# Will this change to a Trainium2 kernel pass its check?

The kernel runs 4 model parts in a row (deberta, fastc, griffin, zamba) on the 8 cores of one Trainium2 chip. It is written with Tile and Bass and kept as a source tree under src/, which a build step joins into one file. The check builds it, runs it in the instruction-level simulator with the race detector on, and compares the outputs with a reference. The source before the change passes.

## The change

~~~diff
--- a/src/common/consts.py
+++ b/src/common/consts.py
@@ -41,6 +41,8 @@
     def core(self):
         core = self.nc.inline_tensor(core_table(), name="core_c")
         return self.table[:], core[bass.ds(self.pid, 1), :].partition_broadcast(P)
+    def turned(self):
+        self.nc.gpsimd.tensor_copy(self.anti[:], self.anti32[:])
     def picks(self):
         dve = self.nc.vector
         for first, count in ((0, 5), (5, 2)):
--- a/src/common/stream.py
+++ b/src/common/stream.py
@@ -25,6 +25,8 @@
         load(g, n, g.loads[n], calm)
 def free(g, n, reader):
     reader.then_inc(g.ring.freed[n % TURNS], 1)
+def sent(g, source):
+    g.nc.sync.clobber_nop([g.nc.sync.lower_ap(source)])
 def arrived(g, first):
     first.then_inc(g.ring.calm, 1)
 def load(g, n, pieces, calm):
--- a/src/deberta/load.py
+++ b/src/deberta/load.py
@@ -1,23 +1,24 @@
 import concourse.bass as bass
 from src.common import stream, window
 from src.common.arena import BF16, P, WEIGHTS, recut
+from src.common.window import ROWS
 from src.deberta.config import E, FC, KC
 from src.deberta.plan import B_A, B_DOWN, B_O, B_UP, G_A, W_DOWN, W_O, W_QKV, W_UP
 RAW = 3 * E * KC
 def first(g):
-    d, small, act = g.deberta, g.sem.small, g.nc.scalar
+    d, act = g.deberta, g.nc.scalar
     d.w_qkv = [g.arena.put(f"raw_{c}", [P, RAW], BF16, WEIGHTS[0] + n * RAW * 2) for n, c in enumerate("qkv")]
     def x(i):
         view = g.ins["deberta_x"][i * 2 * P : (i + 1) * 2 * P, :].rearrange("(i p) f -> p i f", p=P)
-        stream.bring(g, f"de_x{i}", small[4 + i], act, [((d.x0, d.x1, d.x2)[i][:], view)])
-    def w(n, sem):
-        stream.bring(g, f"de_w{n}", sem, act, [(d.w_qkv[n][:], stream.rows_inner(g.ins["deberta_w_" + "qkv"[n]]))])
+        stream.bring(g, f"de_x{i}", g.sem.small[4 + i], act, [((d.x0, d.x1, d.x2)[i][:], view)])
     x(0)
     x(1)
-    w(0, small[2])
+    weights(g, 0, g.nc.sync)
     x(2)
-    w(1, small[3])
-    w(2, g.ring.landed[W_QKV])
+    weights(g, 1, act)
+def weights(g, n, queue):
+    out, sem = g.deberta.w_qkv[n], (g.sem.small[2], g.sem.small[3], g.ring.landed[W_QKV])[n]
+    stream.bring(g, f"de_w{n}", sem, queue, [(out[:], stream.rows_inner(g.ins["deberta_w_" + "qkv"[n]]))])
 def run(g):
     nc, ins, d = g.nc, g.ins, g.deberta
     w = lambda n: ins["deberta_" + n]
@@ -25,22 +26,19 @@
     rows = [(d.rows[i : i + 1, at : at + E], w("b_" + n)[bass.ds(first, E)].unsqueeze(0)) for i, n in enumerate("qkv") for at, first in ((0, odd * P), (E, E))]
     rows += [(d.rows[at : at + k, :], w(n)[:].rearrange("(k p) -> k p", p=P)) for at, n, k in ((G_A, "g_a", KC), (B_A, "b_a", KC), (B_UP, "b_up", FC))]
     stream.bring(g, "de_rows", g.sem.small[0], nc.sync, rows)
-    stream.bring(g, "de_far", g.sem.small[1], nc.sync, [(d.far_a[:], hankel(g, d.far_a, odd * 2, 0)), (d.far_b[:], hankel(g, d.far_b, 1, 384 - 384 * odd))])
-    nc.gpsimd.memset(d.flat[:], 0.0)
-    items = [g.c.core()]
+    stream.bring(g, "de_far", g.sem.small[1], nc.sync, [(d.far_a[:], hankel(g, d.far_a, odd * 2, 0))])
+    weights(g, 2, nc.sync)
+    for t in (d.ka[E:P, :], d.kb[0:E, :], d.mixt[:], d.flat[:]):
+        nc.gpsimd.memset(t, 0.0)
+    items = [(d.far_b[:], hankel(g, d.far_b, 1, 384 - 384 * odd)), g.c.core()]
     items += [(d.xr[at : at + n, :], w("x")[bass.ds(first, n), :]) for first, n, at in window.pieces(g.c.pid)]
     items += [(d.flat[lane : lane + 1, :], w(n)[:].unsqueeze(0)) for n, lane in (("b_o", B_O), ("b_down", B_DOWN))]
     stream.bring(g, "de_small", g.sem.small[7], nc.sync, items)
-    stream.feed(g, W_O, W_UP + 1)
-def clear(g):
-    d = g.deberta
-    for t in (d.ka[E:P, :], d.kb[0:E, :], d.mixt[:]):
-        g.nc.gpsimd.memset(t, 0.0)
-    g.nc.gpsimd.tensor_copy(g.c.anti[:], g.c.anti32[:])
+    stream.feed(g, W_O, W_UP + 2)
 def late(g):
     d = g.deberta
-    stream.feed(g, W_UP + 2, W_UP + 2, 1)
-    items = [(d.wide[:, i, :], g.ins["deberta_" + n][:].unsqueeze(0).partition_broadcast(P)) for i, n in enumerate(("g_a", "b_a", "g_m", "b_m"))]
+    stream.sent(g, d.mixt[:])
+    items = [(d.wide[0:ROWS, i, :], g.ins["deberta_" + n][:].unsqueeze(0).partition_broadcast(ROWS)) for i, n in enumerate(("g_a", "b_a", "g_m", "b_m"))]
     stream.bring(g, "de_wide", g.sem.small[4], g.nc.sync, items)
 def hankel(g, out, row, first):
     far = g.ins["deberta_pos_bias"]
--- a/src/deberta/project.py
+++ b/src/deberta/project.py
@@ -32,15 +32,15 @@
         for i in range(4):
             turn_x(g, i, turned, laid_a, laid_d)
         project(g, 0, Q, (packed, 2), laid_a, laid_d, projected)
+        vectors.turn(g, d.rows, d.cols, COLS, 6, (turned, 5), listed)
         turn_x(g, 4, turned, laid_a, laid_d)
         pack(g, nc.vector, K, packed_d)
         turn_x(g, 5, turned, laid_a, laid_d)
         project(g, 0, K, (packed_d, 2), laid_a, laid_d, projected)
+        finish(g, 0, listed, projected, queried, keyed)
         project(g, 1, Q, (packed, 2), laid_a, laid_d, projected)
-        vectors.turn(g, d.rows, d.cols, COLS, 6, (turned, 7), listed)
         project(g, 1, K, (packed_d, 2), laid_a, laid_d, projected)
-        for j in range(2):
-            finish(g, j, listed, projected, queried, keyed)
+        finish(g, 1, listed, projected, queried, keyed)
         nc.vector.wait_ge(queried, 2)
         nc.vector.tensor_copy(d.qb[:], d.qt[:, bass.ds(g.c.pid_of[nc.vector] % 2 * 384, 384)]).then_inc(queried, 1)
 def pack(g, engine, n, packed):
@@ -57,7 +57,7 @@
     for k in range(KC):
         last = nc.tensor.transpose(bank[:, k, :], (d.x0, d.x1, d.x2)[i // 2][:, i % 2, :].rearrange("p (f k) -> p k f", k=KC)[:, k, :], g.c.eye[:])
     last.then_inc(turned, 1)
-    engine.wait_ge(turned, i + 1)
+    engine.wait_ge(turned, i + 1 + (i >= 4))
     copy(d.xt[:, :, i * P : (i + 1) * P], bank).then_inc(laid, 1)
 def project(g, j, n, packed, laid_a, laid_d, projected):
     pe, d = g.nc.tensor, g.deberta
--- a/src/schedule.py
+++ b/src/schedule.py
@@ -37,7 +37,7 @@
     zamba(g)
 def deberta(g):
     de_project.run(g)
-    de_load.clear(g)
+    g.c.turned()
     fc_load.run(g)
     with Exchange(g.tc, de_sends.heads_outs(g)) as x:
         de_attend.run(g)
@@ -46,9 +46,9 @@
     fc_load.clear(g)
     gr_load.clear(g)
     tables.fetch(g, ACT.Gelu_apprx_tanh)
+    de_load.late(g)
+    stream.feed(g, 5, 11)
     de_mix.run(g)
-    de_load.late(g)
-    stream.feed(g, 5, 11, 1)
     fc_load.prepare(g)
     de_ffn.run(g)
     stream.feed(g, 12, 14)
~~~

## Review

The diff adds stream.sent, a clobber_nop on the sync queue, and feeds without the fourth argument (calm) what two stream.feed calls fed with it. This look is to find how bring, feed, load, calm and arrived in src/common/stream.py work.

~~~text
$ cat -n src/common/stream.py | sed -n '1,70p'
1	from types import SimpleNamespace
2	from src.common.arena import BF16, P, WEIGHTS, recut
3	UNIT = 2048
4	TURNS = 8
5	PLACES = (
6	    (0, 2, ()), (2, 3, ()), (5, 3, ()), (8, 3, ()), (11, 3, ()), (14, 3, ()),
7	    (17, 3, ()), (20, 3, ()), (23, 2, ()), (25, 2, ()), (0, 2, (0,)), (2, 2, (1,)),
8	    (4, 3, (1, 2)), (7, 3, (2, 3)), (10, 1, (3,)), (11, 2, (4,)), (13, 2, (4, 5)), (15, 2, (5,)),
9	    (17, 2, (6,)), (19, 3, (6, 7)), (22, 3, (7, 8)), (0, 3, (10, 11)), (3, 3, (11, 12)), (6, 2, (12, 13)),
10	    (8, 3, (13, 14)), (11, 3, (15, 16)), (14, 3, (16, 17)), (17, 2, (18,)), (19, 2, (19,)), (21, 2, (19, 20)),
11	    (23, 4, (9, 20)), (0, 4, (21, 22)), (4, 2, (22,)), (6, 2, (23,)),
12	)
13	def ring(nc, tc, arena):
14	    put = lambda n, first, units: arena.put(f"load{n}", [P, units * UNIT], BF16, WEIGHTS[0] + first * UNIT * 2)
15	    return SimpleNamespace(
16	        slots=[put(n, first, units) for n, (first, units, _) in enumerate(PLACES)],
17	        landed=[tc.alloc_semaphore(f"landed{i}") for i in range(TURNS)],
18	        freed=[tc.alloc_semaphore(f"freed{i}") for i in range(TURNS)],
19	        calm=tc.alloc_semaphore("calm"),
20	    )
21	def slot(g, n):
22	    return g.ring.slots[n]
23	def feed(g, first, last, calm=0):
24	    for n in range(first, last + 1):
25	        load(g, n, g.loads[n], calm)
26	def free(g, n, reader):
27	    reader.then_inc(g.ring.freed[n % TURNS], 1)
28	def arrived(g, first):
29	    first.then_inc(g.ring.calm, 1)
30	def load(g, n, pieces, calm):
31	    sp, tensor = g.nc.sync, slot(g, n)
32	    landed = g.ring.landed[n % TURNS]
33	    with g.tc.tile_critical(name=f"load{n}", done={(landed, 16 * len(pieces)): [tensor[:]]}):
34	        if calm:
35	            sp.wait_ge(g.ring.calm, calm)
36	        for m in PLACES[n][2]:
37	            sp.wait_ge(g.ring.freed[m % TURNS], m // TURNS + 1)
38	        for first, view, *rest in pieces:
39	            lane, step = rest or (0, view.shape[-1])
40	            out = tensor[lane : lane + view.shape[0], first : first + 1]
41	            runs = [[step, view.shape[1]]] if len(view.shape) == 3 else []
42	            sp.dma_start(out=recut(out, [out.ap[0], *runs, [1, view.shape[-1]]]), in_=view).then_inc(landed, 16)
43	def rows(w, lo, hi):
44	    return w[lo * P : hi * P, :].rearrange("(k p) n -> p k n", p=P)
45	def cols(w, at, n):
46	    return w[:, at : at + n].rearrange("(k p) n -> p k n", p=P)
47	def rows_inner(w):
48	    return w[:, :].rearrange("(p k) n -> p k n", p=P)
49	def bring(g, name, sem, queue, items):
50	    done = {(sem, 16 * len(items)): list({out.tensor.name: g.arena.whole(out) for out, _ in items}.values())}
51	    with g.tc.tile_critical(name=name, done=done):
52	        for out, view in items:
53	            queue.dma_start(out=out, in_=view).then_inc(sem, 16)
~~~

stream.py lines 34-36 show that calm holds the sync queue, and lines 49-53 that bring covers whole tensors through done. This look, from the diff's dropped calm arguments and sent, asks where feed, arrived, free, bring and late are called and where the tiles of the moved loads are placed.

~~~text
$ grep -rnE 'feed\(|arrived\(|stream\.free\(|stream\.bring\(|late\(|\bcalm\b|mixt|far_[ab]\b|d\.wide|"wide"|d\.flat|sem\.small|anti|raw_' src
src/griffin/recur.py:46:                    stream.free(g, W_U + k, last)
src/griffin/recur.py:48:                    stream.arrived(g, last)
src/griffin/mlp.py:46:                    stream.free(g, W_MLP, last)
src/griffin/mlp.py:60:                stream.arrived(g, last)
src/griffin/mlp.py:79:            stream.free(g, W_DOWN, first)
src/griffin/rows.py:57:                    stream.free(g, W_O + k, last)
src/griffin/rows.py:69:            stream.free(g, W_GATE, first)
src/griffin/load.py:24:    stream.bring(g, "gr_small", g.sem.small[2], g.nc.sync, items)
src/deberta/mix.py:13:        (summed, 2): [d.mixr[:], d.w_o[:], d.flat[:], d.xr[:], g.c.pick[:]],
src/deberta/mix.py:34:    bias = lambda out, cols: pe.matmul(out, lhsT=g.c.pick[:, B_O, 0:ROWS], rhs=d.flat[:, cols], start=False, stop=cols is RIGHT)
src/deberta/mix.py:41:                stream.arrived(g, last)
src/deberta/mix.py:44:    stream.free(g, W_O, last)
src/deberta/sends.py:7:    mixt = g.deberta.mixt[:, 0:ROWS]
src/deberta/sends.py:8:    x.scatter(0, recut(mixt, [mixt.ap[0], [OWN, 8], [1, ROWS]]), "R p S a -> S p R a")
src/deberta/plan.py:12:    "far_a": (416, [P, 1408], BF16),
src/deberta/plan.py:13:    "far_b": (3232, [P, 1024], BF16),
src/deberta/plan.py:15:    "wide": (6816, [P, 4, D], BF16),
src/deberta/plan.py:40:    "mixt": (32160, [P, LEFT + T + RIGHT], BF16),
src/deberta/ffn.py:20:        (summed, 1): [g.c.ones[:], d.hid[:], d.hi[:], d.lo[:], d.flat[:], g.c.pick[:], g.c.eye[:], *(w[:] for w in d.w_down)],
src/deberta/ffn.py:24:        (shaped, 4): [d.y[:], d.res[:], d.mv[:], d.wide[:], *arena.held(0)],
src/deberta/ffn.py:37:            last = pe.matmul(out, lhsT=g.c.pick[:, B_DOWN, 0:ROWS], rhs=d.flat[:, cols], start=False, stop=True)
src/deberta/ffn.py:46:        dve.scalar_tensor_tensor(d.res[:, cols], out, mean, d.wide[0:ROWS, 0, cols], ALU.subtract, ALU.mult).then_inc(kept, 1)
src/deberta/ffn.py:48:    dve.scalar_tensor_tensor(d.res[:], d.res[:], root, d.wide[0:ROWS, 1, :], ALU.mult, ALU.add).then_inc(kept, 1)
src/deberta/ffn.py:57:        dve.scalar_tensor_tensor(d.res[:, cols], out, mean, d.wide[0:ROWS, 2, cols], ALU.subtract, ALU.mult).then_inc(shaped, 1)
src/deberta/ffn.py:61:        dve.scalar_tensor_tensor(d.y[:, cols], d.res[:, cols], root, d.wide[0:ROWS, 3, cols], ALU.mult, ALU.add).then_inc(shaped, 1)
src/deberta/attend.py:17:        (scored, TILES): [d.qt[:], d.qb[:], d.ka[:], d.kb[:], d.far_a[:], d.far_b[:], g.c.anti[:]],
src/deberta/attend.py:24:        (stored, 2): [d.mixt[:], *arena.held(6, 7), d.cols[:]],
src/deberta/attend.py:25:        (closed, 2): [d.mixt[:], *arena.held(6, 7), d.cols[:]],
src/deberta/attend.py:64:                    stream.free(g, W_QKV, last)
src/deberta/attend.py:76:    q, k, far = (d.qb, d.kb, d.far_b[:, 256 - P * i :]) if n >= 6 else (d.qt, d.ka, d.far_a[:, 640 - P * i :])
src/deberta/attend.py:82:        pe.matmul(s[:, j, :], lhsT=g.c.anti[:], rhs=far[:, cols], start=True, stop=False)
src/deberta/attend.py:114:        nc.scalar.activation(d.mixt[lanes, LEFT + first * P : LEFT + (first + count) * P], src, ACT.Identity, bias=bias).then_inc(stored, 1)
src/deberta/attend.py:116:        out = d.mixt[lanes, bass.ds(g.c.pid_of[nc.vector] % 2 * 384 + (LEFT + (first - 6) * P), count * P)]
src/deberta/load.py:8:    d, small, act = g.deberta, g.sem.small, g.nc.scalar
src/deberta/load.py:9:    d.w_qkv = [g.arena.put(f"raw_{c}", [P, RAW], BF16, WEIGHTS[0] + n * RAW * 2) for n, c in enumerate("qkv")]
src/deberta/load.py:12:        stream.bring(g, f"de_x{i}", small[4 + i], act, [((d.x0, d.x1, d.x2)[i][:], view)])
src/deberta/load.py:14:        stream.bring(g, f"de_w{n}", sem, act, [(d.w_qkv[n][:], stream.rows_inner(g.ins["deberta_w_" + "qkv"[n]]))])
src/deberta/load.py:27:    stream.bring(g, "de_rows", g.sem.small[0], nc.sync, rows)
src/deberta/load.py:28:    stream.bring(g, "de_far", g.sem.small[1], nc.sync, [(d.far_a[:], hankel(g, d.far_a, odd * 2, 0)), (d.far_b[:], hankel(g, d.far_b, 1, 384 - 384 * odd))])
src/deberta/load.py:29:    nc.gpsimd.memset(d.flat[:], 0.0)
(93 lines in all)
~~~

stream.py gave the feed rules; the callers are still unknown. This look, from the src/schedule.py hunks, asks in what program order late, feed, de_mix.run and the clears stand.

~~~text
$ cat -n src/schedule.py | sed -n '1,80p'
1	from concourse import mybir
2	from src.common import stream, tables
3	from src.common.arena import BF16, WORK
4	from src.common.consts import Consts
5	from src.common.exchange import Exchange
6	from src.common.window import OWN
7	from src.deberta import attend as de_attend, ffn as de_ffn, load as de_load, mix as de_mix, plan as de_plan, project as de_project, sends as de_sends
8	from src.fastc import attend as fc_attend, close as fc_close, conv as fc_conv, half as fc_half, load as fc_load, plan as fc_plan, project as fc_project, sends as fc_sends
9	from src.griffin import enter as gr_enter, load as gr_load, mlp as gr_mlp, plan as gr_plan, recur as gr_recur, rows as gr_rows, sends as gr_sends
10	from src.zamba import close as za_close, enter as za_enter, load as za_load, mix as za_mix, plan as za_plan, sends as za_sends
11	ACT = mybir.ActivationFunctionType
12	def place(g):
13	    g.loads = de_plan.loads(g.ins) | fc_plan.loads(g.ins) | gr_plan.loads(g.ins)
14	    shift = lambda plan, by: {n: (at + by, *rest) for n, (at, *rest) in plan.items()}
15	    fc_at = max(de_plan.END, za_plan.END)
16	    gr_at = fc_at + fc_plan.END
17	    work = gr_at + gr_plan.END
18	    lay = lambda name, consts, at, plan: g.arena.lay(name, shift(consts, at) | shift(plan, work), WORK)
19	    g.deberta = lay("de", de_plan.CONSTS, 0, de_plan.WORK)
20	    g.fastc = lay("fc", fc_plan.CONSTS, fc_at, fc_plan.WORK)
21	    g.griffin = lay("gr", gr_plan.CONSTS, gr_at, gr_plan.WORK)
22	    g.zamba = lay("za", za_plan.CONSTS, 0, za_plan.WORK)
23	    dram = lambda name, shape: g.nc.dram_tensor(name, shape, BF16)
24	    g.y_all = [dram("y0_all", [8, OWN, 768]), dram("y1_all", [8, OWN, 512]), dram("y2_all", [512, 8, 128])]
25	def run(g):
26	    place(g)
27	    g.c = Consts(g.nc, g.arena)
28	    g.c.index()
29	    de_load.first(g)
30	    g.c.made()
31	    g.loads |= za_plan.loads(g.ins, g.c.pid)
32	    de_load.slots(g)
33	    de_load.run(g)
34	    deberta(g)
35	    fastc(g)
36	    griffin(g)
37	    zamba(g)
38	def deberta(g):
39	    de_project.run(g)
40	    de_load.clear(g)
41	    fc_load.run(g)
42	    with Exchange(g.tc, de_sends.heads_outs(g)) as x:
43	        de_attend.run(g)
44	        de_sends.heads(g, x)
45	    g.c.picks()
46	    fc_load.clear(g)
47	    gr_load.clear(g)
48	    tables.fetch(g, ACT.Gelu_apprx_tanh)
49	    de_mix.run(g)
50	    de_load.late(g)
51	    stream.feed(g, 5, 11, 1)
52	    fc_load.prepare(g)
53	    de_ffn.run(g)
54	    stream.feed(g, 12, 14)
55	    gr_load.run(g)
56	    tables.fetch(g, ACT.Silu)
57	def fastc(g):
58	    fc_half.run(g, 1)
59	    tables.fetch(g, ACT.Exp)
60	    za_load.run(g)
61	    with Exchange(g.tc, fc_sends.keys_outs(g) + de_sends.rows_outs(g)) as x:
62	        fc_project.keys(g)
63	        fc_sends.keys(g, x)
64	        de_sends.rows(g, x, 2)
65	    fc_project.queries(g)
66	    fc_attend.run(g)
67	    stream.feed(g, 15, 18, 2)
68	    fc_load.late(g)
69	    stream.feed(g, 19, 22, 2)
70	    tables.fetch(g, ACT.Sigmoid)
71	    fc_conv.run(g)
72	    stream.feed(g, 23, 24)
73	    fc_half.run(g, 2)
74	    stream.feed(g, 25, 27)
75	def griffin(g):
76	    gr_load.prepare(g)
77	    tables.fetch(g, ACT.Gelu_apprx_tanh)
78	    with Exchange(g.tc, gr_sends.u_outs(g) + fc_sends.rows_outs(g)) as x:
79	        fc_close.run(g)
80	        gr_enter.scale(g)
~~~

The grep and schedule.py lines 49-51 showed that late and feed(5,11,1) follow de_mix.run, and that mix.py line 41 raises calm. Hazards: bytes under load 4 to 11 and wide overwritten early, a queue cycle, and landed counts. This look asks what offsets overlap in plan.py.

~~~text
$ cat -n src/deberta/plan.py | sed -n '1,80p'
1	from src.common.arena import BF16, F32, P
2	from src.common.stream import cols, rows
3	from src.common.window import LEFT, RIGHT, ROWS
4	from src.deberta.config import D, E, FC, KC, T
5	B_O, B_DOWN = 0, 1
6	B_Q, B_K, B_V, G_A, B_A, B_UP = 0, 1, 2, 3, 9, 15
7	COLS = 39
8	W_QKV, W_O, W_UP, W_DOWN = 0, 1, 2, 5
9	CONSTS = {
10	    "rows": (0, [40, P], BF16),
11	    "cols": (256, [P, 40], F32),
12	    "far_a": (416, [P, 1408], BF16),
13	    "far_b": (3232, [P, 1024], BF16),
14	    "flat": (5280, [P, D], BF16),
15	    "wide": (6816, [P, 4, D], BF16),
16	    "xr": (12960, [ROWS, D], BF16),
17	}
18	END = 14496
19	WORK = {
20	    "x0": (0, [P, 2, D], BF16),
21	    "x1": (3072, [P, 2, D], BF16),
22	    "x2": (6144, [P, 2, D], BF16),
23	    "pt": (0, [P, 2, 6, 384], BF16),
24	    "xt": (9216, [P, KC, T], BF16),
25	    "hid": (9216, [P, FC, ROWS], BF16),
26	    "hi": (14400, [ROWS, D], BF16),
27	    "lo": (15936, [ROWS, D], BF16),
28	    "w": (18432, [P, 3, KC, P], BF16),
29	    "res": (18432, [ROWS, D], F32),
30	    "qt": (23040, [P, T], BF16),
31	    "qb": (24576, [P, 384], BF16),
32	    "cen": (23040, [ROWS, D], BF16),
33	    "ka": (25344, [P, T], BF16),
34	    "x1t": (25344, [P, KC, ROWS], BF16),
35	    "v": (26880, [P, 6, P], BF16),
36	    "y": (26880, [ROWS, D], BF16),
37	    "p": (37088, [P, 3, T], BF16),
38	    "diag": (31488, [P, 2, P], BF16),
39	    "stat": (32000, [P, 9, 4], F32),
40	    "mixt": (32160, [P, LEFT + T + RIGHT], BF16),
41	    "mixr": (33728, [P, 8, ROWS], BF16),
42	    "bn": (35456, [ROWS, 2, 6], F32),
43	    "mv": (35520, [ROWS, 4], F32),
44	    "kb": (35552, [P, T], BF16),
45	}
46	def loads(ins):
47	    w = lambda n: ins["deberta_w_" + n]
48	    out = {}
49	    heads = w("o")[:, :].rearrange("(i h e) n -> e i h n", i=4, h=3)
50	    out[W_O] = [(j * D, heads[:, :, h, :], lane, 2 * D) for j in range(2) for h, lane in ((2 * j, 0), (1, E))]
51	    for i in range(3):
52	        out[W_UP + i] = [(0, cols(w("up"), 1024 * i, 1024))]
53	        out[W_DOWN + i] = [(0, rows(w("down"), 8 * i, 8 * i + 8))]
54	    return out
~~~

schedule.py lines 49-51 put late and the feed after de_mix.run, while the change puts them ahead of it. From mix.py line 41, this look asks what de_mix.run waits on, what it reads and when calm is raised.

~~~text
$ cat -n src/deberta/mix.py | sed -n '1,60p'
1	from src.common import clock, norms, stream
2	from src.common.window import ROWS
3	from src.deberta.config import D, EPS, KC
4	from src.deberta.plan import B_A, B_O, G_A, W_O
5	LEFT, RIGHT = slice(0, 512), slice(512, 768)
6	def sums(g):
7	    return g.arena.bank(0)[0:ROWS, :], g.arena.bank(1)[0:ROWS, 0:256]
8	def run(g):
9	    nc, d, arena = g.nc, g.deberta, g.arena
10	    summed, s = g.sem.pe[0], g.sem.norm
11	    left, right = sums(g)
12	    done = {
13	        (summed, 2): [d.mixr[:], d.w_o[:], d.flat[:], d.xr[:], g.c.pick[:]],
14	        (s.tallied, 4): [d.bn[:]],
15	        (s.rooted, 1): [g.c.root[:]],
16	        (s.shifted, 1): [d.mv[:]],
17	        (s.centred_d, 1): arena.held(0),
18	        (s.centred_a, 1): arena.held(0),
19	        (s.flipped, 2): [d.cen[:], g.c.eye[:], g.c.ones[:], *arena.held(6)],
20	        (s.fed_d, 4): [d.x1t[:], d.cols[:], *arena.held(4)],
21	        (s.fed_a, 2): [d.x1t[:], *arena.held(5)],
22	    }
23	    with g.tc.tile_critical(name="de_mix", done=done):
24	        add_up(g, (left, right), summed)
25	        norms.moments(g, 0, ((left, (summed, 1)), (right, (summed, 2))), d.bn, d.mv, EPS)
26	        norms.centre(g, 0, (("dve", left, d.cen[:, LEFT]), ("act", right, d.cen[:, RIGHT])), d.mv)
27	        clock.keep(g, 6, 7)
28	        parts = ((range(0, 4), 4, (s.centred_d, 1), "dve"), (range(4, 6), 5, (s.centred_a, 1), "act"))
29	        norms.flip(g, 0, d.cen[:], parts, d.x1t, d.cols[:, G_A : G_A + KC], d.cols[:, B_A : B_A + KC])
30	def add_up(g, outs, summed):
31	    pe, d = g.nc.tensor, g.deberta
32	    for out, cols in zip(outs, (LEFT, RIGHT)):
33	        pe.matmul(out, lhsT=g.c.eye[0:ROWS, 0:ROWS], rhs=d.xr[:, cols], start=True, stop=False)
34	    bias = lambda out, cols: pe.matmul(out, lhsT=g.c.pick[:, B_O, 0:ROWS], rhs=d.flat[:, cols], start=False, stop=cols is RIGHT)
35	    bias(outs[0], LEFT)
36	    clock.keep(g, 6, 24)
37	    for out, cols in zip(outs, (LEFT, RIGHT)):
38	        for r in range(8):
39	            last = pe.matmul(out, lhsT=d.mixr[:, r, :], rhs=d.w_o[:, r * D + cols.start : r * D + cols.stop], start=False, stop=cols is LEFT and r == 7)
40	            if cols is LEFT and r == 0:
41	                stream.arrived(g, last)
42	        if cols is LEFT:
43	            last.then_inc(summed, 1)
44	    stream.free(g, W_O, last)
45	    bias(outs[1], RIGHT).then_inc(summed, 1)
~~~

The grep showed load.py lines 27-29 for de_far and flat. This look, from the diff hunks in src/deberta/load.py, asks how the small semaphores, hankel and slots are used in the unchanged source.

~~~text
$ cat -n src/deberta/load.py | sed -n '1,70p'
1	import concourse.bass as bass
2	from src.common import stream, window
3	from src.common.arena import BF16, P, WEIGHTS, recut
4	from src.deberta.config import E, FC, KC
5	from src.deberta.plan import B_A, B_DOWN, B_O, B_UP, G_A, W_DOWN, W_O, W_QKV, W_UP
6	RAW = 3 * E * KC
7	def first(g):
8	    d, small, act = g.deberta, g.sem.small, g.nc.scalar
9	    d.w_qkv = [g.arena.put(f"raw_{c}", [P, RAW], BF16, WEIGHTS[0] + n * RAW * 2) for n, c in enumerate("qkv")]
10	    def x(i):
11	        view = g.ins["deberta_x"][i * 2 * P : (i + 1) * 2 * P, :].rearrange("(i p) f -> p i f", p=P)
12	        stream.bring(g, f"de_x{i}", small[4 + i], act, [((d.x0, d.x1, d.x2)[i][:], view)])
13	    def w(n, sem):
14	        stream.bring(g, f"de_w{n}", sem, act, [(d.w_qkv[n][:], stream.rows_inner(g.ins["deberta_w_" + "qkv"[n]]))])
15	    x(0)
16	    x(1)
17	    w(0, small[2])
18	    x(2)
19	    w(1, small[3])
20	    w(2, g.ring.landed[W_QKV])
21	def run(g):
22	    nc, ins, d = g.nc, g.ins, g.deberta
23	    w = lambda n: ins["deberta_" + n]
24	    odd = g.c.pid % 2
25	    rows = [(d.rows[i : i + 1, at : at + E], w("b_" + n)[bass.ds(first, E)].unsqueeze(0)) for i, n in enumerate("qkv") for at, first in ((0, odd * P), (E, E))]
26	    rows += [(d.rows[at : at + k, :], w(n)[:].rearrange("(k p) -> k p", p=P)) for at, n, k in ((G_A, "g_a", KC), (B_A, "b_a", KC), (B_UP, "b_up", FC))]
27	    stream.bring(g, "de_rows", g.sem.small[0], nc.sync, rows)
28	    stream.bring(g, "de_far", g.sem.small[1], nc.sync, [(d.far_a[:], hankel(g, d.far_a, odd * 2, 0)), (d.far_b[:], hankel(g, d.far_b, 1, 384 - 384 * odd))])
29	    nc.gpsimd.memset(d.flat[:], 0.0)
30	    items = [g.c.core()]
31	    items += [(d.xr[at : at + n, :], w("x")[bass.ds(first, n), :]) for first, n, at in window.pieces(g.c.pid)]
32	    items += [(d.flat[lane : lane + 1, :], w(n)[:].unsqueeze(0)) for n, lane in (("b_o", B_O), ("b_down", B_DOWN))]
33	    stream.bring(g, "de_small", g.sem.small[7], nc.sync, items)
34	    stream.feed(g, W_O, W_UP + 1)
35	def clear(g):
36	    d = g.deberta
37	    for t in (d.ka[E:P, :], d.kb[0:E, :], d.mixt[:]):
38	        g.nc.gpsimd.memset(t, 0.0)
39	    g.nc.gpsimd.tensor_copy(g.c.anti[:], g.c.anti32[:])
40	def late(g):
41	    d = g.deberta
42	    stream.feed(g, W_UP + 2, W_UP + 2, 1)
43	    items = [(d.wide[:, i, :], g.ins["deberta_" + n][:].unsqueeze(0).partition_broadcast(P)) for i, n in enumerate(("g_a", "b_a", "g_m", "b_m"))]
44	    stream.bring(g, "de_wide", g.sem.small[4], g.nc.sync, items)
45	def hankel(g, out, row, first):
46	    far = g.ins["deberta_pos_bias"]
47	    view = far[row : row + 1, bass.ds(first, P)] if isinstance(row, int) else far[bass.ds(row, 1), bass.ds(first, P)]
48	    return recut(view, [[1, P], [1, out.shape[1]]])
49	def slots(g):
50	    d = g.deberta
51	    d.w_o = stream.slot(g, W_O)
52	    d.w_up, d.w_down = ([stream.slot(g, n + i) for i in range(3)] for n in (W_UP, W_DOWN))
~~~

mix.py showed that mix frees W_O (line 44), and stream.py line 7 makes load 11 wait for that free. Hazards: load 11 ahead of its freer, load 9 raising landed[1] before mix waits on it. This look asks where Tile defines tile_critical, done and clobber_nop.

~~~text
$ grep -rnE 'def tile_critical|clobber_nop|done: |\bdone\b.*(sem|dict)|def lower_ap|critical.*(wait|overlap|order)' lib/concourse
(library or docs, not printed)
~~~

mix.py line 44 frees W_O in the section that now follows load 11. This look, from arena.put and arena.whole in stream.py lines 14 and 50, asks how the arena gives tiles that share bytes to Tile.

~~~text
$ grep -rnE . src/common/arena.py
1:from types import SimpleNamespace
2:from concourse import bass, mybir
3:BF16 = mybir.dt.bfloat16
4:F32 = mybir.dt.float32
5:SIZE = {BF16: 2, F32: 4}
6:P = 128
7:CONSTS = (16512, 16512 + 5632)
8:WEIGHTS = (CONSTS[1], CONSTS[1] + 9 * 12288)
9:WORK = (WEIGHTS[1], 229344)
10:class Arena:
11:    def __init__(self, nc):
12:        self.nc, self.at, self.placed = nc, {}, {}
13:        self.slab = nc.alloc_sbuf_tensor("slab", [P, (WORK[1] - CONSTS[0]) // 4], F32)
14:        self.pairs = [nc.alloc_psum_tensor(f"pair{i}", [P, 1024], F32) for i in range(2)]
15:        self.singles = [nc.alloc_psum_tensor(f"bank{i}", [P, 512], F32) for i in range(4, 8)]
16:    def place(self, region, name, shape, dtype=BF16):
17:        at = self.at.setdefault(region, region[0])
18:        self.at[region] = at + -(-nbytes(shape, dtype) // 32) * 32
19:        assert self.at[region] <= region[1], f"{name}: region ends at {region[1]}, needs {self.at[region]}"
20:        return self.put(name, shape, dtype, at)
21:    def put(self, name, shape, dtype, at):
22:        tensor = self.nc.alloc_sbuf_tensor_at(name, list(shape), dtype, offset=at)
23:        self.placed[tensor.name] = tensor
24:        return tensor
25:    def lay(self, layer, plan, region):
26:        out = SimpleNamespace()
27:        for name, (at, shape, dtype) in plan.items():
28:            assert at % 32 == 0 and region[0] + at + nbytes(shape, dtype) <= region[1], f"{layer} {name}: {at} + {nbytes(shape, dtype)}"
29:            setattr(out, name, self.put(f"{layer}_{name}", shape, dtype, region[0] + at))
30:        return out
31:    def bank(self, i, dtype=F32):
32:        ap = self.pairs[i // 2][:, i % 2 * 512 : i % 2 * 512 + 512] if i < 4 else self.singles[i - 4][:]
33:        return ap if dtype == F32 else ap.bitcast(dtype)
34:    def pair(self, i, width):
35:        return self.pairs[i][:].rearrange("p (b n) -> p b n", b=2)[:, :, 0:width]
36:    def whole(self, ap):
37:        return self.placed[ap.tensor.name][:]
38:    def held(self, *banks):
39:        return [self.pairs[b // 2][:] if b < 4 else self.singles[b - 4][:] for b in banks]
40:def nbytes(shape, dtype):
(46 lines in all)
~~~

The grep pointed to tile_rust.pyi line 849 for tile_critical, and arena.py lines 21-24 place tiles at fixed offsets of one SBUF. This look asks what done orders on entry and afterwards, when a later section reads bytes that an earlier load writes.

~~~text
$ cat -n lib/concourse/tile_rust.pyi | sed -n '849,925p'
(library or docs, not printed)
~~~

The grep pointed to bass_primitives_rust.pyi line 180 for clobber_nop. This look, from stream.sent and from stream.py line 33, asks what the docs say of done, of manually placed tensors that overlap, and of clobber_nop.

~~~text
$ grep -rnE 'done=|clobber_nop|tile_critical.*(done|order|overlap)|overlap.*(tensor|bytes|slot)|alloc_sbuf_tensor_at' docs
(library or docs, not printed)
~~~

The docs grep pointed to 02-tile.md lines 118 to 180 on sections with done and on aliases: tensors that alloc_sbuf_tensor_at placed on shared bytes under different names. Between sections, and where a section begins or ends, Tile treats uses of two such aliases as if they touched the same bytes of a single tensor. This look asks whether de_mix, as later reader of load1's bytes, must then wait for load11, and how values of a shared semaphore count.

~~~text
$ cat -n docs/trainium-docs/programming-models/02-tile.md | sed -n '130,185p'
(library or docs, not printed)
~~~

By 02-tile.md lines 153 and 154, de_mix, now traced behind load 11, would wait for it, while the body of load 11 waits for freed[1]. Open: can anything before de_mix.run raise freed[1]? This look asks for all freers in src/.

~~~text
$ grep -rnE 'stream\.free\(|[^.]\bfree\(|freed|^W_[A-Z_, ]*=' src
src/griffin/recur.py:46:                    stream.free(g, W_U + k, last)
src/griffin/mlp.py:46:                    stream.free(g, W_MLP, last)
src/griffin/mlp.py:79:            stream.free(g, W_DOWN, first)
src/griffin/rows.py:57:                    stream.free(g, W_O + k, last)
src/griffin/rows.py:69:            stream.free(g, W_GATE, first)
src/griffin/plan.py:8:W_U, W_Y, W_GATE, W_O, W_MLP, W_DOWN = 19, 21, 23, 24, 26, 27
src/deberta/mix.py:44:    stream.free(g, W_O, last)
src/deberta/plan.py:8:W_QKV, W_O, W_UP, W_DOWN = 0, 1, 2, 5
src/deberta/attend.py:64:                    stream.free(g, W_QKV, last)
src/common/stream.py:18:        freed=[tc.alloc_semaphore(f"freed{i}") for i in range(TURNS)],
src/common/stream.py:26:def free(g, n, reader):
src/common/stream.py:27:    reader.then_inc(g.ring.freed[n % TURNS], 1)
src/common/stream.py:37:            sp.wait_ge(g.ring.freed[m % TURNS], m // TURNS + 1)
src/common/ffn.py:14:                    stream.free(g, loads[q * 4 + i], last)
src/common/ffn.py:28:            stream.free(g, loads[f], last)
src/fastc/project.py:66:        stream.free(g, W_QKV, last)
src/fastc/conv.py:41:                    stream.free(g, W_MID, last)
src/fastc/conv.py:51:        stream.free(g, W_PW2, last)
src/zamba/plan.py:8:W_Z, W_U, W_O = 28, 30, 32
~~~

The list answers the question: the deberta freers are attend.py line 64 (load 0), mix.py line 44 (load 1) and common/ffn.py lines 14 and 28; the fastc and griffin freers are traced later. So freed[1] is raised by mix first, while load 11 is now traced ahead of mix. This step is to find whether that cycle stops the check.

## Verdict

1. The change traces late and stream.feed(g, 5, 11) before de_mix.run, drops calm, orders the queue by a clobber_nop on mixt, and moves smaller loads and memsets.
2. PLACES in stream.py lines 5-12 puts load 1 (W_O) at units 2 to 4 and load 11 at units 2 to 3. Load 11 waits in its body for freed[1] >= 1 (lines 36-37).
3. Before, schedule.py lines 49-51 traced mix first. Mix read w_o and freed it (mix.py lines 39 and 44), then load 11 overwrote it.
4. Now load 11 is the earlier writer. load0 and later slots come from alloc_sbuf_tensor_at under different names, and by 02-tile.md line 154 Tile treats uses of two such aliases, between sections and where a section begins or ends, as if they touched the same bytes of a single tensor. The w_o matmuls of mix therefore wait for load 11 to land. Load 11 waits for freed[1], which mix raises after those matmuls. The grep of src/ shows no freer of load 1 traced earlier. This cycle weighs most and likely fires.
5. Load 9 shares landed[1] with load 1; by line 157 a section's increment of a semaphore listed in done is held back until the section before it has reached its full count (line 174 excepts increments from other cores, and these loads make none), which closes that hazard. Load 10 waits for load 0, freed in attend.py line 64, traced earlier.
6. mixt ends at 32160 + 2 * 780 = 33720, as LEFT + RIGHT is 12; mixr starts at 33728.
7. Open: the transpose counts in project.py, whose whole order was not read, and the wide rows and moved memsets. They weigh less than the cycle.

Forecast: deadlock.

## The check

~~~text
tile_stack_deberta_fastc_griffin_zamba.py: 47 modules, 2436 lines
E   concourse.bass_interp.DeadlockException: Deadlock detected!
Core 1 deadlocked waiting for Sem134 (shifted), sem=0 is_ge 1 in I-6346
Core 1 deadlocked waiting for Sem101 (pe0), sem=9 is_ge 10 in I-1051
Core 1 deadlocked waiting for Sem132 (tallied), sem=0 is_ge 4 in I-1060
Core 1 deadlocked waiting for Sem149 (freed1), sem=0 is_ge 1 in I-1002
Core 1 deadlocked waiting for Sem143 (landed3), sem=16 is_ge 32 in I-6345
(cores stuck: [0, 1, 2, 3, 4, 5, 6, 7]; every core's waits and its program are in check.log)
1 failed
~~~

## Finding the cause

The run stopped with freed1 at 0 in I-1002 and landed3 at 16 of 32 in I-6345, which fits the cycle of load 11 and mix. This look asks which engines hold I-1002 and I-6345 in check.log and what stands there.

~~~text
$ grep -rnE 'I-(1002|6345|1003|1051)\b' check.log
18: Core 1 deadlocked waiting for Sem101 (pe0), sem=9 is_ge 10 in instruction I-1051
20: Core 1 deadlocked waiting for Sem149 (freed1), sem=0 is_ge 1 in instruction I-1002
21: Core 1 deadlocked waiting for Sem143 (landed3), sem=16 is_ge 32 in instruction I-6345
74: I-1003:  SP DMACopy no_sync_deps=[I-1002] wait:S[landed3]>=16 out=[dt.bfloat16@timed_kernel/load11_105_set:[[4096, 128], [512, 8], [1, 512]]] in=[dt.bfloat16@fastc_w_f1down_set+524288:[[512, 128], [65536, 8], [1, 512]]] queue=qSPDynamicHW mode=Copy oob_is_err=True cce_op=AluOpType.bypass single_packet=False ant_dge
75: I-4409:  SP br no_sync_deps=[I-1003] target=tile_context_88_test_tile_stack_deberta_fastc_griffin_zamba_after_critical_1000_load11  layer=timed_kernel
100: I-1052: DVE BNStats no_sync_deps=[I-1051] wait:S[act0]>=12 out=[dt.float32@timed_kernel/de_bn_159_set:[[12, 108], [1, 6]]] in=[dt.float32@pair0_set:[[1024, 108], [1, 512]]]  update:S[tallied]++1 layer=timed_kernel
1856: Core 0 deadlocked waiting for Sem101 (pe0), sem=9 is_ge 10 in instruction I-1051
1858: Core 0 deadlocked waiting for Sem149 (freed1), sem=0 is_ge 1 in instruction I-1002
1859: Core 0 deadlocked waiting for Sem143 (landed3), sem=16 is_ge 32 in instruction I-6345
1912: I-1003:  SP DMACopy no_sync_deps=[I-1002] wait:S[landed3]>=16 out=[dt.bfloat16@timed_kernel/load11_105_set:[[4096, 128], [512, 8], [1, 512]]] in=[dt.bfloat16@fastc_w_f1down_set+524288:[[512, 128], [65536, 8], [1, 512]]] queue=qSPDynamicHW mode=Copy oob_is_err=True cce_op=AluOpType.bypass single_packet=False ant_d
1913: I-4409:  SP br no_sync_deps=[I-1003] target=tile_context_88_test_tile_stack_deberta_fastc_griffin_zamba_after_critical_1000_load11  layer=timed_kernel
1963: I-1052: DVE BNStats no_sync_deps=[I-1051] wait:S[act0]>=12 out=[dt.float32@timed_kernel/de_bn_159_set:[[12, 108], [1, 6]]] in=[dt.float32@pair0_set:[[1024, 108], [1, 512]]]  update:S[tallied]++1 layer=timed_kernel
3584: Core 6 deadlocked waiting for Sem101 (pe0), sem=9 is_ge 10 in instruction I-1051
3586: Core 6 deadlocked waiting for Sem149 (freed1), sem=0 is_ge 1 in instruction I-1002
3587: Core 6 deadlocked waiting for Sem143 (landed3), sem=16 is_ge 32 in instruction I-6345
3640: I-1003:  SP DMACopy no_sync_deps=[I-1002] wait:S[landed3]>=16 out=[dt.bfloat16@timed_kernel/load11_105_set:[[4096, 128], [512, 8], [1, 512]]] in=[dt.bfloat16@fastc_w_f1down_set+524288:[[512, 128], [65536, 8], [1, 512]]] queue=qSPDynamicHW mode=Copy oob_is_err=True cce_op=AluOpType.bypass single_packet=False ant_d
3641: I-4409:  SP br no_sync_deps=[I-1003] target=tile_context_88_test_tile_stack_deberta_fastc_griffin_zamba_after_critical_1000_load11  layer=timed_kernel
3782: I-1052: DVE BNStats no_sync_deps=[I-1051] wait:S[act0]>=12 out=[dt.float32@timed_kernel/de_bn_159_set:[[12, 108], [1, 6]]] in=[dt.float32@pair0_set:[[1024, 108], [1, 512]]]  update:S[tallied]++1 layer=timed_kernel
4087: Core 3 deadlocked waiting for Sem101 (pe0), sem=9 is_ge 10 in instruction I-1051
[cut]
~~~

The deadlock names freed1 and landed3. This look, for the patch, asks for the exact lines around late and feed in the changed src/schedule.py.

~~~text
$ grep -rnE 'stream\.feed|late\(|de_mix|prepare' src/schedule.py
7:from src.deberta import attend as de_attend, ffn as de_ffn, load as de_load, mix as de_mix, plan as de_plan, project as de_project, sends as de_sends
49:    de_load.late(g)
50:    stream.feed(g, 5, 11)
51:    de_mix.run(g)
52:    fc_load.prepare(g)
54:    stream.feed(g, 12, 14)
67:    stream.feed(g, 15, 18, 2)
68:    fc_load.late(g)
69:    stream.feed(g, 19, 22, 2)
72:    stream.feed(g, 23, 24)
74:    stream.feed(g, 25, 27)
76:    gr_load.prepare(g)
86:    stream.feed(g, 28, 29, 3)
88:    za_load.prepare(g)
99:    stream.feed(g, 30, 31, 4)
121:    stream.feed(g, 32, 33, 5)
~~~

check.log shows I-1002 waiting for freed1 >= 1, I-1003 the SP DMA into load11 behind it, and I-6345 waiting for landed3 >= 32. This run asks whether moving load 11 alone behind de_mix.run cures the cycle.

The run stops on all 8 cores. SP holds I-1002, wait freed1 >= 1, ahead of I-1003, the DMA into load11. I-6345 waits for landed3 >= 32, with landed3 at 16 from load 3. PLACES places load 1 (W_O) at units 2 to 4 and load 11 at units 2 to 3, so they are aliases. The line stream.feed(g, 5, 11), moved to line 50 of src/schedule.py ahead of de_mix.run, makes load 11 the earlier write, and Tile makes the w_o matmul of mix.py line 39 wait for its landed count. Load 11 waits for freed1, which mix.py line 44 raises with the last of those matmuls. The DVE wait for pe0 (I-1051) follows from the stuck PE, and the wait for tallied follows from that, since I-1052, behind I-1051 on DVE, raises tallied.

~~~diff
--- a/src/schedule.py
+++ b/src/schedule.py
@@ -47,8 +47,9 @@
     gr_load.clear(g)
     tables.fetch(g, ACT.Gelu_apprx_tanh)
     de_load.late(g)
-    stream.feed(g, 5, 11)
+    stream.feed(g, 5, 10)
     de_mix.run(g)
+    stream.feed(g, 11, 11)
     fc_load.prepare(g)
     de_ffn.run(g)
     stream.feed(g, 12, 14)
~~~

The kernel likely passes: loads 5 to 10 still start ahead of mix, and mix waits for landed1 without landed3 at 32. Load 11 then follows the free of W_O. The residual risk lies in the transpose counts of project.py and the smaller wide rows, which were not read in full.

~~~text
tile_stack_deberta_fastc_griffin_zamba.py: 47 modules, 2437 lines
Relative error of output 0 in the simulator: 3.128e-03
Relative error of output 1 in the simulator: 4.646e-03
Relative error of output 2 in the simulator: 7.251e-03
Relative error of output 3 in the simulator: 8.437e-03
1 passed
~~~

The fix was run again with one part left out at a time (lines of the changed kernel):
- src/schedule.py:50: needed; without it: E   concourse.bass_interp.DeadlockException: Deadlock detected!
- src/schedule.py:52: needed; without it: E   concourse.bass_interp.WorkerFailure: Worker process crashed during simulation: 1 (exit code 1), 2 (exit code 1), 3 (exit code 1), 4 (exit code 1), 5 (exit code 1), 6 (exit code 1), 7 (exit code 1)

## Why

The change traced stream.feed(g, 5, 11) in src/schedule.py ahead of de_mix.run. In PLACES of src/common/stream.py, load 11 lies on units 2 to 3 and load 1, the W_O weights, on units 2 to 4. This closed a cycle: the w_o matmuls of src/deberta/mix.py waited for load 11 to land (landed3 at 16 of 32), while SP, ahead of the DMA into load11, waited for freed1 >= 1, which line 44 raises on the last of those matmuls. With loads 5 to 10 before de_mix.run and load 11 after it, the check passed; without the edit at line 50 it deadlocked again. In these runs, load 11 traced before the mix that frees load 1 deadlocked, while load 11 traced only after that mix, as in the original source and the fix, passed.

Read before the verdict: src/common/stream.py:1-70, src/schedule.py:1-80, src/deberta/plan.py:1-80, src/deberta/mix.py:1-60, src/deberta/load.py:1-70, lib/concourse/tile_rust.pyi:849-925, docs/trainium-docs/programming-models/02-tile.md:130-185.
